# Will this change to a Trainium2 kernel pass its check?

The kernel runs 3 model parts in a row (dcn, ernie, nllbd) on the 8 cores of one Trainium2 chip. It is written with Tile and Bass and kept as a source tree under src/, which a build step joins into one file. The check builds it, runs it in the instruction-level simulator with the race detector on, and compares the outputs with a reference. The source before the change passes.

## The change

~~~diff
--- a/src/ernie/attention.py
+++ b/src/ernie/attention.py
@@ -16,17 +16,22 @@
         self.banks = scores, turned, mixed
         self.p, self.pt, self.mo = (k.new(f"{part.name}.{n}") for n in ("p", "pt", "mo"))
     def steps(self):
-        pending = None
-        for turn, s in enumerate(self.part.units):
-            now = (s, turn, self.exponents(s, turn, self.scores(s, turn)))
-            if pending:
-                self.mix(*pending)
-            pending = now
+        units = list(enumerate(self.part.units))
+        flight = []
+        for unit in units + [None, None]:
+            if unit:
+                flight.append([*unit, self.exponents(*unit, self.scores(*unit))])
+            out = self.product(*flight[-3][:2]) if len(flight) > 2 and flight[-3] else None
+            if len(flight) > 1 and flight[-2]:
+                self.flip(*flight[-2])
+            if out is not None:
+                self.keep(flight[-3][1], out)
+            if not unit:
+                flight.append(None)
             yield
-        self.mix(*pending)
         self.k.exchange.swap([(self.k[f"{self.part.name}.mp"][:], self.mo[:])])
         yield
-    def scores(self, s, turn):
+    def scores(self, turn, s):
         k, nc, tiles = self.k, self.k.nc, s // 2 + 1
         keys = k["ernie.kvall"][:, :, 0, :].rearrange("p j (t n) -> p t j n", n=c.KEYS)
         rows = k["ernie.q"][:, s].rearrange("p h n -> p (h n)")
@@ -41,24 +46,27 @@
                 nc.tensor.matmul(ps[:, n - 1], lhsT=k.ident[:], rhs=k["ernie.mask"][:, s % 2], start=False, stop=True)
             out.append(ps[:, :n].rearrange("p t j n -> p (t j n)"))
         return out
-    def exponents(self, s, turn, ps):
+    def exponents(self, turn, s, ps):
         p = self.p[:, turn % 3]
         out = [p[:, 4 * i : 4 * i + x.shape[1] // 128].rearrange("p t n -> p (t n)") for i, x in enumerate(ps)]
         softmax.exponents(self.k, ps, out, self.k["ernie.st"][:, s], self.k["ernie.tops"][:, s], c.SCALE)
         return out
-    def mix(self, s, turn, p):
-        k, nc, tiles = self.k, self.k.nc, s // 2 + 1
-        _, turned, mixed = self.banks
+    def flip(self, turn, s, p):
+        k, turned, tiles = self.k, self.banks[1], s // 2 + 1
         softmax.normalize(k, p, k["ernie.st"][:, s], k["ernie.tops"][:, s])
         pt = k.arena.bank(turned[turn % len(turned)], (128, c.KEY_TILES, 128), BF16, name="turn")
         for t in range(tiles):
-            nc.tensor.transpose(pt[:, t, :], self.p[:, turn % 3, t, :], k.ident[:])
-        flipped = self.pt[:, turn % 2, :tiles]
-        nc.scalar.copy(flipped, pt[:, :tiles])
+            k.nc.tensor.transpose(pt[:, t, :], self.p[:, turn % 3, t, :], k.ident[:])
+        k.nc.scalar.copy(self.pt[:, turn % 2, :tiles], pt[:, :tiles])
+    def product(self, turn, s):
+        k, mixed, tiles = self.k, self.banks[2], s // 2 + 1
         out = k.arena.bank(mixed[turn % len(mixed)], (128, 128), F32, name="mix")
         for t in range(tiles):
-            nc.tensor.matmul(out[:], lhsT=k["ernie.v"][:, t, :], rhs=flipped[:, t, :], start=t == 0, stop=t == tiles - 1)
+            w = self.pt[:, turn % 2, t, :]
+            k.nc.tensor.matmul(out[:], lhsT=k["ernie.v"][:, t, :], rhs=w, start=t == 0, stop=t == tiles - 1)
+        return out
+    def keep(self, s, out):
         at = s * c.ROWS - self.part.first
         mo = self.mo[:, :, at : at + c.ROWS]
-        nc.vector.tensor_copy(mo, out[:].rearrange("p (h n) -> p h n", n=c.ROWS))
+        self.k.nc.vector.tensor_copy(mo, out[:].rearrange("p (h n) -> p h n", n=c.ROWS))
 
--- a/src/nllbd/attention.py
+++ b/src/nllbd/attention.py
@@ -16,7 +16,7 @@
         if mask is not None:
             nc.tensor.matmul(s[:], lhsT=k.ident[: c.POS, : c.POS], rhs=mask, start=False, stop=True)
         softmax.exponents(k, [s[:]], [p[:, h, :n]], *_stats(k, step, h), c.SCALE)
-    fill("softmax")
+    fill(f"softmax {step}")
     for h in range(c.HEADS):
         softmax.normalize(k, [p[:, h, :n]], *_stats(k, step, h))
     mixed = k.arena.bank(banks[0], (128, c.POS), F32, name="mix")
--- a/src/nllbd/plan.py
+++ b/src/nllbd/plan.py
@@ -8,16 +8,16 @@
 OWN = ("b_q", "b_k", "b_cq", "b_ck", "b_up")
 BIAS_ROWS = ("b_v", "b_cv", "b_o", "b_co", "b_down")
 ROWS = 8 * len(NORMS) + 4 + 4
-SMALL = ("ck", "cv", "q", "k", "v", "o", "cq", "co")
-MEM, RUN = "nllbd.mem", "nllbd.run"
+SMALL = {"memory": ("ck", "cv"), "small": ("q", "k", "v", "o", "cq", "co")}
+MEM, RUN = "ernie.qkv", "nllbd.run"
 BUFFERS = [
-    ("nllbd.vec.rows", (ROWS, 128), BF16, "dcn.load", MEM),
+    ("nllbd.vec.rows", (ROWS, 128), BF16, "dcn.c1", MEM),
     ("nllbd.vec.cols", (128, ROWS), F32, "dcn.load", RUN),
     ("nllbd.rows", (1, len(BIAS_ROWS), 128), BF16, "dcn.load", RUN),
     ("nllbd.tq", (c.POS, 1), F32, "dcn.load", MEM),
     ("nllbd.tk", (c.POS, c.POS), F32, "dcn.load", MEM),
     ("nllbd.mask", (c.POS, c.POS), BF16, "dcn.load", RUN),
-    ("nllbd.mem.n", (128, c.MEM_TILES, 1024), BF16, "early.attn", MEM),
+    ("nllbd.mem.n", (128, c.MEM_TILES, 1024), BF16, "dcn.c1", MEM),
     ("nllbd.mem.t", (128, c.KT, c.MEM), BF16, MEM, MEM),
     ("nllbd.ck", (128, c.MEM), BF16, MEM, RUN),
     ("nllbd.cv", (128, c.MEM_TILES, c.OWN), BF16, MEM, RUN),
@@ -50,6 +50,8 @@
     w = lambda n: ins["nllbd_w_" + n].rearrange("(k p) n -> p k n", p=128)
     def whole(name, shape):
         return Load("nllbd." + name, shape, [(lambda t: t[:], w(name))])
-    small = [(lambda t, i=i: t[:, i], w(n)) for i, n in enumerate(SMALL)]
-    return [Load("nllbd.small", (8, 8, 128), small), whole("up", (8, c.HIDDEN)), whole("down", (32, 128))]
+    def several(load):
+        parts = [(lambda t, i=i: t[:, i], w(n)) for i, n in enumerate(SMALL[load])]
+        return Load("nllbd." + load, (len(parts), 8, 128), parts)
+    return [several("memory"), several("small"), whole("up", (8, c.HIDDEN)), whole("down", (32, 128))]
 
--- a/src/nllbd/proj.py
+++ b/src/nllbd/proj.py
@@ -6,7 +6,8 @@
 ACT = mybir.ActivationFunctionType
 ALU = mybir.AluOpType
 def small(k, name):
-    return k.stream.get("nllbd.small")[:, plan.SMALL.index(name)]
+    load = next(load for load, names in plan.SMALL.items() if name in names)
+    return k.stream.get("nllbd." + load)[:, plan.SMALL[load].index(name)]
 def heads(k, w, x, bias, out, bank):
     acc = Accumulators(k, [bank], x.shape[2], 1)
     project(k, acc, [0], [(w, 0, x, c.KT)])
--- a/src/schedule.py
+++ b/src/schedule.py
@@ -64,22 +64,21 @@
         early, late = ernie_config.EARLY, ernie_config.LATE
         qkv.own(k)
         qkv.peer(k)
+        k.nllbd_vec.turn(4)
+        nllbd_tables.mask(k)
+        steps(memory.run(k, [6, 7]))
+        k.stream.release("nllbd.memory")
         attention.values(k, 0)
-        memory.fetch(k, k.nc.sync)
-        nllbd_tables.fetch(k, k.nc.sync)
         rest = other_work(k, late)
         fill = lambda gap: steps(rest, FILL.get(gap, 0))
         front(k, early, fill)
-        k.nllbd_vec.turn(5)
-        nllbd_tables.mask(k)
-        steps(memory.run(k, [6, 7]))
         layer.run(k, [4, 5, 6, 7], fill)
         steps(rest)
-        done1 = k.done1
         store(k, 0, [(*k.done0, k.y0[:, :])], k.y0[:, :])
-        store(k, 1, [(*done1, k.y1[:, :]), (*k.done2, k.y1[:, :])], k.y1[:, :])
+        store(k, 1, [(*k.done1, k.y1[:, :]), (*k.done2, k.y1[:, :])], k.y1[:, :])
         k.exchange.finish()
-FILL = {"mo": 4, "x1": 2, "pp": 2, "over": 2, "m0": 5, "y0": 4, "norm c": 1, "m1": 4, "y1": 4, "norm m": 1, "hid": 5, "y2": 4}
+FILL = {"mo": 4, "x1": 2, "pp": 3, "over": 3}
+FILL |= {"m0": 3, "y0": 4, "norm c": 2, "softmax 1": 1, "m1": 5, "y1": 5, "norm m": 2, "hid": 6, "y2": 4}
 def steps(work, n=None):
     for _ in work if n is None else range(n):
         if n is not None:
@@ -94,7 +93,12 @@
     deep.first(k, 1, [4, 5])
     cross.layer(k, 1, [0, 1])
     k.stream.hold(k["dcn.x2o"])
-    k.stream.follow(ernie_plan.loads(k.ins, me) + nllbd_plan.loads(k.ins, me))
+    ernie, nllbd = ernie_plan.loads(k.ins, me), nllbd_plan.loads(k.ins, me)
+    k.stream.follow(ernie[:3])
+    memory.fetch(k, k.nc.sync)
+    k.stream.follow(nllbd[:1] + ernie[3:4])
+    nllbd_tables.fetch(k, k.nc.sync)
+    k.stream.follow(ernie[4:] + nllbd[1:])
     deep.second(k, 0, 2)
     cross.layer(k, 2, [0, 1])
     deep.second(k, 1, 3, lambda: norm.center(k, 6))
~~~

## Review

Nothing has been printed beyond the change itself. This look opens src/schedule.py to find out in what order the stages, loads, fetches and attention steps run around the moved lines.

~~~text
$ cat -n src/schedule.py | sed -n '1,80p'
1	from contextlib import ExitStack
2	from concourse import mybir
3	from src.common import consts, norms
4	from src.common.arena import Arena
5	from src.common.exchange import Exchange
6	from src.common.kernel import Kernel
7	from src.common.spmd import Core
8	from src.common.stream import SLOT, Stream
9	from src.dcn import config as dcn_config
10	from src.dcn import cross, deep, load, norm
11	from src.dcn import out as dcn_out
12	from src.dcn import plan as dcn_plan
13	from src.ernie import attention, mlp, oproj, qkv
14	from src.ernie import config as ernie_config
15	from src.ernie import out as ernie_out
16	from src.ernie import plan as ernie_plan
17	from src.ernie import tables as ernie_tables
18	from src.nllbd import config as nllbd_config
19	from src.nllbd import inputs, layer, memory
20	from src.nllbd import plan as nllbd_plan
21	from src.nllbd import tables as nllbd_tables
22	BF16 = mybir.dt.bfloat16
23	ET = mybir.EngineType
24	STAGES = [
25	    *("dcn.load", "dcn.c0", "dcn.d1", "dcn.c1", "dcn.d2", "dcn.d3", "ernie.qkv"),
26	    *("early.attn", "early.mlp", "nllbd.mem", "nllbd.run", "late.attn", "late.mlp"),
27	]
28	BESIDE = {
29	    "late.attn": {"early.attn", "early.mlp", "nllbd.mem", "nllbd.run"},
30	    "late.mlp": {"early.mlp", "nllbd.mem", "nllbd.run"},
31	}
32	RING = 27
33	def buffers():
34	    ring = [("ring", (128, RING * SLOT // 2), BF16, STAGES[0], STAGES[-1])]
35	    fixed = [(n, s, d, STAGES[0], STAGES[-1]) for n, s, d in consts.BUFFERS]
36	    return ring + fixed + dcn_plan.BUFFERS + ernie_plan.BUFFERS + nllbd_plan.BUFFERS
37	def shards():
38	    return dcn_config.shards() | ernie_config.shards() | nllbd_config.shards()
39	def run(tc, ins, outs):
40	    nc = tc.nc
41	    k = Kernel(tc, ins, outs)
42	    with ExitStack() as stack:
43	        k.arena = Arena(tc, STAGES, buffers(), BESIDE)
44	        k.arena.open(stack)
45	        k.y0 = nc.dram_tensor("y0_rank0", [1024, 1024], BF16)
46	        k.y1 = nc.dram_tensor("y1_rank0", [768, 1024], BF16)
47	        landing = dcn_plan.SHARED + ernie_plan.SHARED + nllbd_plan.SHARED
48	        for name in landing:
49	            k.new(name)
50	        shared = [k[n][:] for n in landing] + [k.y0[:, :], k.y1[:, :]]
51	        me = Core(nc.sync)
52	        load.vectors(k, nc.scalar)
53	        load.fetch(k, load.tiles(k), me, nc.sync)
54	        k.stream = Stream(tc, k.arena.sbuf_pool, k.arena.where["ring"], RING, nc.sync)
55	        k.stream.follow(dcn_plan.loads(ins, me))
56	        ernie_tables.fetch(k, me, nc.sync)
57	        consts.build(k)
58	        k.exchange = stack.enter_context(Exchange(tc, sems=48, shared=shared))
59	        norms.load_tables(k)
60	        stages(k, me)
61	def stages(k, me):
62	    with k.tc.manual_schedule(engines={ET.PE, ET.Activation, ET.DVE, ET.Pool, ET.SP}):
63	        first_layer(k, me)
64	        early, late = ernie_config.EARLY, ernie_config.LATE
65	        qkv.own(k)
66	        qkv.peer(k)
67	        attention.values(k, 0)
68	        memory.fetch(k, k.nc.sync)
69	        nllbd_tables.fetch(k, k.nc.sync)
70	        rest = other_work(k, late)
71	        fill = lambda gap: steps(rest, FILL.get(gap, 0))
72	        front(k, early, fill)
73	        k.nllbd_vec.turn(5)
74	        nllbd_tables.mask(k)
75	        steps(memory.run(k, [6, 7]))
76	        layer.run(k, [4, 5, 6, 7], fill)
77	        steps(rest)
78	        done1 = k.done1
79	        store(k, 0, [(*k.done0, k.y0[:, :])], k.y0[:, :])
80	        store(k, 1, [(*done1, k.y1[:, :]), (*k.done2, k.y1[:, :])], k.y1[:, :])
~~~

Line 24-32 give the stage order, the BESIDE table and RING = 27; memory work moves from after front to before attention.values. What do the rest of schedule.py, front and other_work, contain?

~~~text
$ cat -n src/schedule.py | sed -n '80,150p'
80	        store(k, 1, [(*done1, k.y1[:, :]), (*k.done2, k.y1[:, :])], k.y1[:, :])
81	        k.exchange.finish()
82	FILL = {"mo": 4, "x1": 2, "pp": 2, "over": 2, "m0": 5, "y0": 4, "norm c": 1, "m1": 4, "y1": 4, "norm m": 1, "hid": 5, "y2": 4}
83	def steps(work, n=None):
84	    for _ in work if n is None else range(n):
85	        if n is not None:
86	            next(work, None)
87	def first_layer(k, me):
88	    load.turn(k)
89	    k.tmp = k.new("dcn.tmp")
90	    k.dcn_vec.turn(6)
91	    k.dcn_vec.add("d3", "n", dcn_config.KT)
92	    cross.layer(k, 0, [0, 1])
93	    deep.first(k, 0, [2, 3])
94	    deep.first(k, 1, [4, 5])
95	    cross.layer(k, 1, [0, 1])
96	    k.stream.hold(k["dcn.x2o"])
97	    k.stream.follow(ernie_plan.loads(k.ins, me) + nllbd_plan.loads(k.ins, me))
98	    deep.second(k, 0, 2)
99	    cross.layer(k, 2, [0, 1])
100	    deep.second(k, 1, 3, lambda: norm.center(k, 6))
101	    norm.variance(k, 7)
102	    last = deep.Third(k, [0, 1, 4, 5])
103	    last.own()
104	    ernie_tables.build(k, 6)
105	    norm.finish(k)
106	    last.peer()
107	    norm.output(k, last.acc)
108	def other_work(k, part):
109	    yield from attention.Attention(k, part, [0, 1], [2], [3]).steps()
110	    yield from oproj.run(k, part, [0, 1])
111	    norms.load_tables(k)
112	    oproj.peer(k, part, 2)
113	    yield
114	    yield from mlp.up(k, part, [(2, 3), (0, 1)])
115	    yield from mlp.down(k, part, [[0, 1, 2, 3]] * 2)
116	    ernie_out.turn(k, part, [0, 1])
117	    k.done2 = ernie_out.send(k, part)
118	    k.stream.release(*("ernie." + n for n in ("o", "gate", "up", "down")))
119	    yield
120	def store(k, i, waits, gathered):
121	    k.exchange.on_rank0(waits, [ET.SP], lambda: k.nc.sync.dma_start(out=k.outs[i][:, :], in_=gathered))
122	def front(k, part, fill):
123	    steps(attention.Attention(k, part, [4, 5], [6], [7]).steps())
124	    fill("mo")
125	    steps(oproj.run(k, part, [4]))
126	    fill("x1")
127	    oproj.peer(k, part, 5)
128	    steps(mlp.up(k, part, [(6, 7), (4, 5)]))
129	    steps(mlp.down(k, part, [[6], [7]], lambda: fill("pp")))
130	    ernie_out.turn(k, part, [4])
131	    inputs.hand_over(k, k[part.name + ".out0"])
132	    k.done1 = ernie_out.send(k, part)
133	    steps(dcn_out.send(k, [6, 7]))
~~~

The stream is built at line 54 of src/schedule.py with a ring of 27 slots. How do get, release, hold and follow in src/common/stream.py order the loads and slots?

~~~text
$ cat -n src/common/stream.py | sed -n '1,80p'
1	import math
2	from concourse import mybir
3	from src.common.spmd import span
4	SLOT = 4 * 1024
5	def fetch(tc, engine, sem, moves, tiles):
6	    with tc.tile_critical(done={(sem, 16 * len(moves)): tiles}):
7	        for dst, src in moves:
8	            engine.dma_start(out=dst, in_=src).then_inc(sem, 16)
9	class Load:
10	    def __init__(self, name, shape, parts):
11	        self.name, self.shape, self.parts = name, shape, parts
12	        self.slots = -(-2 * math.prod(shape) // SLOT)
13	class Stream:
14	    def __init__(self, tc, pool, base, slots, engine):
15	        self.tc, self.pool, self.base, self.n, self.engine = tc, pool, base, slots, engine
16	        self.sems = [tc.alloc_semaphore(f"slot{i}") for i in range(slots)]
17	        self.loads, self.cursor = [], 0
18	        self.owner = [None] * slots
19	        self.tiles, self.at = {}, {}
20	    def take(self, load):
21	        at = self.cursor if self.cursor + load.slots <= self.n else 0
22	        if any(self.owner[at : at + load.slots]):
23	            return None
24	        self.owner[at : at + load.slots] = [load.name] * load.slots
25	        self.cursor = (at + load.slots) % self.n
26	        name, dtype = "w_" + load.name.replace(".", "_"), mybir.dt.bfloat16
27	        self.tiles[load.name] = self.pool.tile([128, *load.shape], dtype, name=name, offset=self.base + at * SLOT)
28	        self.at[load.name] = at
29	        return self.tiles[load.name]
30	    def issue(self, load, tile):
31	        moves = [(view(tile), src) for view, src in load.parts]
32	        fetch(self.tc, self.engine, self.sems[self.at[load.name]], moves, [tile])
33	    def follow(self, loads):
34	        self.loads += loads
35	        self.pump()
36	    def pump(self):
37	        while self.loads and (tile := self.take(self.loads[0])) is not None:
38	            self.issue(self.loads.pop(0), tile)
39	    def hold(self, tile):
40	        self.engine.keepalive_nop([self.engine.lower_ap(tile[:])])
41	    def get(self, name):
42	        assert name in self.tiles, f"{name} is not loaded: the ring is too small or out of order"
43	        return self.tiles[name]
44	    def both(self, name):
45	        return self.get(name + ".0"), self.get(name + ".1")
46	    def release(self, *names):
47	        for name in names:
48	            assert name in self.owner, name
49	            self.owner = [None if o == name else o for o in self.owner]
50	        self.pump()
51	def rows_own_first(core, w, half, cols):
52	    n = half // 128
53	    parts = []
54	    for i, start in enumerate(core.halves(half)):
55	        src = w[span(start, half), cols].rearrange("(k p) n -> p k n", p=128)
56	        parts.append((lambda t, i=i: t[:, i * n : (i + 1) * n, :], src))
57	    return parts
58	def halves(name, core, w, half, cols):
59	    for i, start in enumerate(core.halves(half)):
60	        src = w[span(start, half), cols].rearrange("(k p) n -> p k n", p=128)
61	        yield Load(f"{name}.{i}", (half // 128, cols.stop - cols.start), [(lambda t: t[:], src)])
~~~

The change reworks the steps of the attention part. What does src/ernie/attention.py hold before the change, including values and the callers of exponents?

~~~text
$ cat -n src/ernie/attention.py | sed -n '1,70p'
1	from concourse import mybir
2	from src.common import softmax
3	from src.ernie import config as c
4	F32, BF16 = mybir.dt.float32, mybir.dt.bfloat16
5	def values(k, bank):
6	    pt = k.arena.bank(bank, (128, c.KEY_TILES, c.DIM), BF16, name="turn")
7	    vt = k.new("ernie.vt")
8	    k.nc.scalar.copy(vt[:], k["ernie.kvall"][:, :, 1, :].rearrange("p j (t n) -> p t j n", n=c.KEYS))
9	    for t in range(c.KEY_TILES):
10	        k.nc.tensor.transpose(pt[:, t, :], vt[:, t].rearrange("p j n -> p (j n)"), k.ident[:])
11	    k.nc.vector.tensor_copy(k.new("ernie.v")[:], pt[:])
12	    k.new("ernie.st"), k.new("ernie.tops")
13	class Attention:
14	    def __init__(self, k, part, scores, turned, mixed):
15	        self.k, self.part = k, part
16	        self.banks = scores, turned, mixed
17	        self.p, self.pt, self.mo = (k.new(f"{part.name}.{n}") for n in ("p", "pt", "mo"))
18	    def steps(self):
19	        pending = None
20	        for turn, s in enumerate(self.part.units):
21	            now = (s, turn, self.exponents(s, turn, self.scores(s, turn)))
22	            if pending:
23	                self.mix(*pending)
24	            pending = now
25	            yield
26	        self.mix(*pending)
27	        self.k.exchange.swap([(self.k[f"{self.part.name}.mp"][:], self.mo[:])])
28	        yield
29	    def scores(self, s, turn):
30	        k, nc, tiles = self.k, self.k.nc, s // 2 + 1
31	        keys = k["ernie.kvall"][:, :, 0, :].rearrange("p j (t n) -> p t j n", n=c.KEYS)
32	        rows = k["ernie.q"][:, s].rearrange("p h n -> p (h n)")
33	        banks, out = self.banks[0], []
34	        for first in range(0, tiles, 4):
35	            n = min(4, tiles - first)
36	            at = banks[(first // 4 if tiles > 4 else turn) % len(banks)]
37	            ps = k.arena.bank(at, (128, 4, 4, c.KEYS), F32, name="score")
38	            last = first + n == tiles
39	            nc.tensor.matmul(ps[:, :n], lhsT=rows, rhs=keys[:, first : first + n], start=True, stop=not last)
40	            if last:
41	                nc.tensor.matmul(ps[:, n - 1], lhsT=k.ident[:], rhs=k["ernie.mask"][:, s % 2], start=False, stop=True)
42	            out.append(ps[:, :n].rearrange("p t j n -> p (t j n)"))
43	        return out
44	    def exponents(self, s, turn, ps):
45	        p = self.p[:, turn % 3]
46	        out = [p[:, 4 * i : 4 * i + x.shape[1] // 128].rearrange("p t n -> p (t n)") for i, x in enumerate(ps)]
47	        softmax.exponents(self.k, ps, out, self.k["ernie.st"][:, s], self.k["ernie.tops"][:, s], c.SCALE)
48	        return out
49	    def mix(self, s, turn, p):
50	        k, nc, tiles = self.k, self.k.nc, s // 2 + 1
51	        _, turned, mixed = self.banks
52	        softmax.normalize(k, p, k["ernie.st"][:, s], k["ernie.tops"][:, s])
53	        pt = k.arena.bank(turned[turn % len(turned)], (128, c.KEY_TILES, 128), BF16, name="turn")
54	        for t in range(tiles):
55	            nc.tensor.transpose(pt[:, t, :], self.p[:, turn % 3, t, :], k.ident[:])
56	        flipped = self.pt[:, turn % 2, :tiles]
57	        nc.scalar.copy(flipped, pt[:, :tiles])
58	        out = k.arena.bank(mixed[turn % len(mixed)], (128, 128), F32, name="mix")
59	        for t in range(tiles):
60	            nc.tensor.matmul(out[:], lhsT=k["ernie.v"][:, t, :], rhs=flipped[:, t, :], start=t == 0, stop=t == tiles - 1)
61	        at = s * c.ROWS - self.part.first
62	        mo = self.mo[:, :, at : at + c.ROWS]
63	        nc.vector.tensor_copy(mo, out[:].rearrange("p (h n) -> p h n", n=c.ROWS))
~~~

Attention.steps shows the old order; on the new loop the first None pass still sees the last three units, because None is appended only at the end. What constants do the config files of ernie, nllbd and dcn set for units, parts and sizes?

~~~text
$ grep -rnE '^([A-Z_, ]+) = |units|class Part|Part\(' src
src/ernie/config.py:2:STRIDE = 4
src/ernie/config.py:3:TOK = 192
src/ernie/config.py:4:TILE = 96
src/ernie/config.py:5:HALF = 512
src/ernie/config.py:6:KT = HALF // 128
src/ernie/config.py:7:HEADS = 8
src/ernie/config.py:8:DIM = 128
src/ernie/config.py:9:ROWS = 16
src/ernie/config.py:10:UNITS = TOK // ROWS
src/ernie/config.py:11:KEYS = 32
src/ernie/config.py:12:KEY_TILES = TOK // KEYS
src/ernie/config.py:13:HIDDEN = 768
src/ernie/config.py:14:MT = HIDDEN // 128
src/ernie/config.py:15:SCALE = 0.088388348
src/ernie/config.py:16:EPS = 1e-6
src/ernie/config.py:17:NEG = -(2.0**30)
src/ernie/config.py:19:class Part:
src/ernie/config.py:29:    def units(self):
src/ernie/config.py:31:EARLY = Part("early", 0, 48, 3, (48,))
src/ernie/config.py:32:LATE = Part("late", 48, 144, 1, (72, 72))
src/ernie/tables.py:8:ALU = mybir.AluOpType
src/ernie/mlp.py:5:ALU = mybir.AluOpType
src/ernie/mlp.py:6:ACT = mybir.ActivationFunctionType
src/ernie/plan.py:6:BOTH = (128, 2 * c.KT, c.TOK)
src/ernie/plan.py:7:QKV, ATTN = "ernie.qkv", "late.attn"
src/ernie/plan.py:8:BUFFERS = [
src/ernie/plan.py:32:SHARED = ["ernie.kvall"]
src/ernie/plan.py:34:    n, tiles, name = part.n, part.units[0] // 2 + 1, part.name
src/ernie/attention.py:20:        for turn, s in enumerate(self.part.units):
src/ernie/qkv.py:6:ALU = mybir.AluOpType
src/ernie/qkv.py:7:KV, STAT, Q, ROT = 4, 5, (6, 7, 0, 1), (2, 3)
src/ernie/oproj.py:5:ALU = mybir.AluOpType
src/nllbd/proj.py:6:ACT = mybir.ActivationFunctionType
src/nllbd/proj.py:7:ALU = mybir.AluOpType
src/nllbd/config.py:1:POS = 96
src/nllbd/config.py:2:PART = POS // 2
src/nllbd/config.py:3:KT = 8
src/nllbd/config.py:4:DIM = 64
src/nllbd/config.py:5:HEADS = 2
src/nllbd/config.py:6:OWN = HEADS * DIM
(105 lines in all)
~~~

The new loop calls flip, and so softmax.normalize, perhaps twice for one unit. What does src/common/softmax.py do in exponents and in normalize?

~~~text
$ cat -n src/common/softmax.py | sed -n '1,50p'
1	from concourse import mybir
2	ALU = mybir.AluOpType
3	ACT = mybir.ActivationFunctionType
4	AX = mybir.AxisListType
5	def exponents(k, scores, out, cols, parts, scale):
6	    nc, n = k.nc, len(scores)
7	    for i, s in enumerate(scores):
8	        nc.vector.tensor_reduce(parts[:, 0, i : i + 1], s, axis=AX.XY if len(s.shape) > 2 else AX.X, op=ALU.max)
9	    if n > 1:
10	        nc.vector.tensor_tensor(parts[:, 0, 0:1], parts[:, 0, 0:1], parts[:, 0, 1:2], op=ALU.max)
11	    nc.vector.tensor_scalar(cols[:, 0:1], parts[:, 0, 0:1], -scale, None, op0=ALU.mult)
12	    for i, s in enumerate(scores):
13	        nc.scalar.activation(out[i], s, ACT.Exp, bias=cols[:, 0:1], scale=scale, accum_out=parts[:, 1, i : i + 1])
14	def normalize(k, out, cols, parts):
15	    nc = k.nc
16	    if len(out) > 1:
17	        nc.vector.tensor_tensor(parts[:, 1, 0:1], parts[:, 1, 0:1], parts[:, 1, 1:2], op=ALU.add)
18	    nc.vector.reciprocal(cols[:, 1:2], parts[:, 1, 0:1])
19	    for o in out:
20	        nc.vector.tensor_scalar(o, o, cols[:, 1:2], None, op0=ALU.mult)
~~~

The early part starts at 0 with 48 columns and the late part at 48 with 144. Line 29 of src/ernie/config.py defines units. In which order does units list them, and with what counts?

~~~text
$ cat -n src/ernie/config.py | sed -n '17,45p'
17	NEG = -(2.0**30)
18	@dataclass(frozen=True)
19	class Part:
20	    name: str
21	    first: int
22	    n: int
23	    group: int
24	    tiles: tuple
25	    @property
26	    def span(self):
27	        return slice(self.first, self.first + self.n)
28	    @property
29	    def units(self):
30	        return list(reversed(range(self.first // ROWS, (self.first + self.n) // ROWS)))
31	EARLY = Part("early", 0, 48, 3, (48,))
32	LATE = Part("late", 48, 144, 1, (72, 72))
33	def shards():
34	    die = ("core_b", "hbm")
35	    out = {f"ernie_w_{n}": (None, "hbm") for n in ("q", "k", "v", "o")}
36	    out |= {f"ernie_w_{n}": (None, die) for n in ("gate", "up")}
37	    return out | {"ernie_w_down": (die, None)}
38	def rows_of(view, first, n, at):
39	    return view.rearrange("(n s) f -> n s f", s=STRIDE)[first : first + n, at, :].rearrange("n o f -> n (o f)")
~~~

Units run 2, 1, 0 for early and 11 down to 3 for late. With three units the passes give product of turns 0, 0, 1, so turn 2 (unit 0) is never kept in early.mo. Which lines of the library handle a read of memory that was not written, in Tile or in the simulator?

~~~text
$ grep -rnE '[Uu]ninit|[Uu]nwritten|not written|poison|no writer' lib/concourse
(library or docs, not printed)
~~~

The library was searched for unwritten reads just before. How does the swap in src/common/exchange.py read early.mo and send it to the peer?

~~~text
$ grep -rnE . src/common/exchange.py
1:from concourse import mybir
2:from src.common.routes import ENGINES, NODE, Route, engines_in, share
3:CHIP = [list(range(8))]
4:POOL = [mybir.EngineType.Pool]
5:class Exchange:
6:    def __init__(self, tc, sems, shared):
7:        self.tc = tc
8:        self.guard = tc.collective(replica_groups=CHIP, sems=sems, shared_outs=shared)
9:    def __enter__(self):
10:        self.c = self.guard.__enter__()
11:        self.free, self.open = list(self.c.sems), []
12:        return self
13:    def __exit__(self, *args):
14:        return self.guard.__exit__(*args)
15:    def _send(self, slot, plan, done=None):
16:        for arm in self.tc.SwitchCoreId(POOL, n=NODE):
17:            moves = plan(arm.logical % 8)
18:            if not moves:
19:                continue
20:            routes = [Route(arm, to) for to, *_ in moves]
21:            scale = 2 if any(len(engines_in(r.mask)) < ENGINES for r in routes) and len({m[0] for m in moves}) == 1 else 1
22:            engines = share([r.mask for r in routes], [m[3] // scale for m in moves])
23:            transfers = [r.transfer(m[1], m[2], e, slot) for r, m, e in zip(routes, moves, engines)]
24:            self.c.remote_dma_fused(transfers, local_sem=done)
25:    def _full(self, plan, landing, late):
26:        slot, done = self.free.pop(0), self.free.pop(0)
27:        self._send(slot, plan, done)
28:        self.c.wait_inc(slot, ENGINES, acquire=landing, expected_ns=late)
29:        self.open.append(done)
30:    def swap(self, pairs, late=3000):
31:        each = ENGINES // len(pairs)
32:        plan = lambda rank: [(rank ^ 1, dst, src, each) for dst, src in pairs]
33:        self._full(plan, [d for d, _ in pairs], late)
34:    def die(self, landing, source, late=3000):
35:        slot = self.free.pop(0)
36:        plan = lambda rank: [(rank ^ q, landing[:, q - 1], source(q), 5) for q in (1, 2, 3)]
37:        self._send(slot, plan)
38:        self.c.wait_inc(slot, 15, acquire=[landing], expected_ns=late)
39:    def gather_half(self, dst, src, late=3000):
40:        plan = lambda rank: [(2 * p + rank % 2, dst(rank // 2), src, 4) for p in range(4)]
(64 lines in all)
~~~

Exchange.swap sends all of mo to the peer. The moved memory work uses banks 4, 6 and 7 right after qkv.peer; which tiles and banks does src/ernie/qkv.py still hold at its end?

~~~text
$ cat -n src/ernie/qkv.py | sed -n '1,75p'
1	from concourse import mybir
2	from src.common import norms
3	from src.common.matmul import Accumulators, project
4	from src.ernie import config as c
5	F32 = mybir.dt.float32
6	ALU = mybir.AluOpType
7	KV, STAT, Q, ROT = 4, 5, (6, 7, 0, 1), (2, 3)
8	def own(k):
9	    k.new("ernie.gx"), k.new("ernie.sq")
10	    _scaled(k, 0, k["dcn.yo"][:, :, 64:])
11	    k.kv_acc = Accumulators(k, [KV], c.TOK, 2)
12	    k.q_acc = [Accumulators(k, [b], c.TOK, 2) for b in Q]
13	    _project(k, 0)
14	def _scaled(k, half, x):
15	    gx, sq = (k[n][:, half * c.KT : (half + 1) * c.KT, :] for n in ("ernie.gx", "ernie.sq"))
16	    norms.gain_and_square(k, x, gx, sq, lambda i: k.ernie_vec.col("g_a", half * c.KT + i))
17	def _project(k, half, kv=True, q=range(4)):
18	    first = half * c.KT
19	    how = dict(first=half == 0, last=half == 1)
20	    gx = k["ernie.gx"][:, first : first + c.KT]
21	    if kv:
22	        project(k, k.kv_acc, range(2), [(k.stream.get("ernie.kv"), first, gx, c.KT)], **how)
23	    for g in q:
24	        w = k.stream.get(f"ernie.q.{g // 2}")
25	        project(k, k.q_acc[g], range(2), [(w, first, gx, c.KT)], column=g % 2 * 2, **how)
26	def peer(k):
27	    nc = k.nc
28	    _scaled(k, 1, k["dcn.yp"][:])
29	    _project(k, 1, q=())
30	    r, tab = k.new("ernie.r"), k.new("ernie.tabr")
31	    ps = norms.column_sums(k, STAT, [k["ernie.sq"][:]], c.TOK)
32	    norms.rstd(k, r[:], ps[:], c.EPS, scale=1.0 / (2 * c.HALF))
33	    nc.vector.tensor_tensor(tab[:], k["ernie.tab"][:], norms.over(r[:], 2), op=ALU.mult)
34	    kv, copies, tmp = k.new("ernie.kv"), k.new("ernie.qs"), k.new("ernie.rope")
35	    nc.vector.tensor_tensor(kv[:, 1, :], k.kv_acc(1), r[:], op=ALU.mult)
36	    rope(k, kv[:, 0:1, :], k.kv_acc.tiles[0][:, 0:1, :], copies[:, 1, 0:1], tmp[:, 1, :, 0:1], ROT[1])
37	    k.stream.release("ernie.kv")
38	    kvall = k["ernie.kvall"]
39	    k.exchange.gather_half(lambda pair: kvall[:, pair], kv[:])
40	    q = k.new("ernie.q")
41	    for g in range(4):
42	        _project(k, 1, kv=False, q=(g,))
43	        out = q[:, :, 2 * g : 2 * g + 2, :].rearrange("p s h n -> p h s n")
44	        rope(k, out, k.q_acc[g].tiles[0][:], copies[:, g % 2], tmp[:, g % 2], ROT[g % 2])
45	    k.stream.release("ernie.q.0", "ernie.q.1")
46	def rope(k, out, raw, copy, tmp, bank):
47	    nc, tab, n = k.nc, k["ernie.tabr"], raw.shape[1]
48	    cos, sin = (norms.over(tab[:, i, :], n) for i in range(2))
49	    nc.scalar.copy(copy, raw)
50	    rot = k.arena.bank(bank, (128, n, c.TOK), F32, name="rot")
51	    for i in range(n):
52	        nc.tensor.matmul(rot[:, i, :], lhsT=k["ernie.turn"][:], rhs=copy[:, i, :], start=i == 0, stop=i == n - 1)
53	    a, b = tmp[:, 0], tmp[:, 1]
54	    nc.vector.tensor_tensor(a, raw, cos, op=ALU.mult)
55	    nc.vector.tensor_tensor(b, rot[:], sin, op=ALU.mult)
56	    if len(out.shape) == 4:
57	        a, b = (x.rearrange("p h (s n) -> p h s n", n=c.ROWS) for x in (a, b))
58	    nc.vector.tensor_tensor(out, a, b, op=ALU.add)
~~~

Bank use in src/ernie/qkv.py ends with reads inside peer, so banks 4, 6 and 7 have their last reads ahead of the memory work. Where in the library is check_uninitialized_reads described?

~~~text
$ grep -rnE '[Uu]ninitiali[sz]ed.?[Rr]ead|check_uninit|reads? (of )?(an )?(uninit|unwritten)|uninitialized (mem|data|tile|SBUF)|ninitReads' lib/concourse
(library or docs, not printed)
~~~

The search for the simulator option pointed to lib/concourse/bass_interp_rust.pyi, lines 453, 465 and 1131. What does the stub say around line 1131?

~~~text
$ cat -n lib/concourse/bass_interp_rust.pyi | sed -n '1125,1185p'
(library or docs, not printed)
~~~

The stub lines show that the executor of a core has shadow memories, has check_uninitialized_reads on by default and, for host access by name, can raise on bytes last written by another tile. The question settled here is the outcome of the new loop. Still open: exact arena offsets, which were not worked out, and the vectors and proj helpers.

## Verdict

1. The change delays Attention's product by one more turn, moves the nllbd memory work ahead of attention.values, splits the small load and reorders loads.
2. Before, src/ernie/attention.py 26 mixed the last pending unit before the swap at 27, so all of mo was written.
3. Now None is appended at the end of a pass. Early units are 2, 1, 0 (src/ernie/config.py 30). Pass 3 still sees turns 0, 1, 2: it repeats product of turn 0 and flip of turn 1. Pass 4 sees turns 1, 2, None: product of turn 1, flip of turn 2. Product and keep of turn 2 (unit 0) never run, so early.mo columns 0 to 15 stay unwritten. Late loses unit 3 likewise.
4. Exchange.swap (src/common/exchange.py 30 to 32) sends the whole of mo. bass_interp_rust.pyi 1131 has check_uninitialized_reads on by default; the read likely stops there. Weighs most.
5. The repeated flip also normalizes turn 1 twice (softmax.py 14 to 20): wrong values, but later to show.
6. Ring: memory takes 1 slot and small 3, within 27; slots are reused only after release (stream.py 22). Likely closed.
7. Banks 4, 6, 7: last reads stand in qkv.py 35 to 44, ahead of the memory work.

Forecast: bad read.

## The check

~~~text
tile_stack_dcn_ernie_nllbd.py: 37 modules, 1401 lines
E   concourse.bass_interp.WorkerFailure: Worker process crashed during simulation: 1 (exit code 1), 2 (exit code 1), 3 (exit code 1), 4 (exit code 1), 5 (exit code 1), 6 (exit code 1), 7 (exit code 1)
E   Worker 1 raised RuntimeError: Attempt to read data for sbuf tensor early_mo_2193 (id: 109) accessed memory that's potentially conflicting with
E     - dcn_x2p_101 (debug: Some(OpDebugInfo(OpDebugInfoData { op_name: None, tensorizer_id: None, filename: Some("tile_stack_dcn_ernie_nllbd.py"), lineno: Some(42), bass_funcname: Some("common_arena__Arena.sb"), kernel_name: Some("test_tile_stack_dcn_ernie_nllbd:timed_kernel"), 
E     - dcn_x3o_1246 (debug: Some(OpDebugInfo(OpDebugInfoData { op_name: None, tensorizer_id: None, filename: Some("tile_stack_dcn_ernie_nllbd.py"), lineno: Some(42), bass_funcname: Some("common_arena__Arena.sb"), kernel_name: Some("test_tile_stack_dcn_ernie_nllbd:timed_kernel"), 
E    [len(self.mem_ids) = 160]
E   caused by RuntimeError: in instruction I-2249: OpDebugInfo(OpDebugInfoData { op_name: None, tensorizer_id: None, filename: Some("tile_stack_dcn_ernie_nllbd.py"), lineno: Some(96), bass_funcname: Some("common_exchange__Exchange._send"), kernel_name: Some("test_tile_stack_dcn_ernie_nllbd:timed_kernel"), 
E   (The other workers' errors are in this exception's `raised`, and on stderr.)
1 failed
~~~

## Finding the cause

The verdict run showed worker 1 reading early_mo in Exchange._send over bytes of dcn_x2p and dcn_x3o, which fits the predicted missing unit. The question for this run is whether appending None before the product and flip of its pass leaves a kernel that passes.

The message names a read of early_mo in I-2249, issued by Exchange._send, that meets bytes last written through dcn_x2p and dcn_x3o. The new Attention.steps runs two passes with None after the units, but appends None to flight only at the end of a pass. Early has the units 2, 1, 0. The first None pass still finds turns 0, 1, 2, so it repeats product and keep of turn 0 and flip of turn 1. The second finds turns 1, 2, None, so it keeps turn 1 and flips turn 2. Turn 2, unit 0, is never kept, and columns 0 to 15 of early.mo stay unwritten when swap sends the whole tile. The lines "if not unit: flight.append(None)" at the end of the loop set it off.

~~~diff
--- a/src/ernie/attention.py
+++ b/src/ernie/attention.py
@@ -19,15 +19,12 @@
         units = list(enumerate(self.part.units))
         flight = []
         for unit in units + [None, None]:
-            if unit:
-                flight.append([*unit, self.exponents(*unit, self.scores(*unit))])
+            flight.append([*unit, self.exponents(*unit, self.scores(*unit))] if unit else None)
             out = self.product(*flight[-3][:2]) if len(flight) > 2 and flight[-3] else None
             if len(flight) > 1 and flight[-2]:
                 self.flip(*flight[-2])
             if out is not None:
                 self.keep(flight[-3][1], out)
-            if not unit:
-                flight.append(None)
             yield
         self.k.exchange.swap([(self.k[f"{self.part.name}.mp"][:], self.mo[:])])
         yield
~~~

Each unit is flipped once and kept once, so early.mo and late.mo are fully written before their swaps and the bad read is gone. The check likely passes; the arena offsets and the moved memory work remain less certain.

~~~text
tile_stack_dcn_ernie_nllbd.py: 37 modules, 1398 lines
Relative error of output 0 in the simulator: 4.282e-03
Relative error of output 1 in the simulator: 5.258e-03
Relative error of output 2 in the simulator: 6.212e-03
1 passed
~~~

The fix was run again with one part left out at a time (lines of the changed kernel):
- src/ernie/attention.py:22: needed; without it: E   concourse.bass_interp.WorkerFailure: Worker process crashed during simulation: 1 (exit code 1), 2 (exit code 1), 3 (exit code 1), 4 (exit code 1), 5 (exit code 1), 6 (exit code 1), 7 (exit code 1)
- src/ernie/attention.py:29: needed; without it: E   concourse.bass_interp.WorkerFailure: Worker process crashed during simulation: 1 (exit code 1), 2 (exit code 1), 4 (exit code 1), 6 (exit code 1), 8 (exit code 1)

## Why

In the changed src/ernie/attention.py, Attention.steps appended None to flight only at the end of a pass without a unit. The first such pass saw the same last three entries again: for the early units 2, 1, 0 it repeated product and keep of turn 0 and flip of turn 1, and the last pass kept turn 1. Unit 0 was never kept, so columns 0 to 15 of early.mo stayed unwritten when Exchange.swap sent the tile. The failing run names a read of early_mo over bytes of dcn_x2p and dcn_x3o. With None appended before product and flip, the check passed; leaving out either edit made it fail, with no tensor printed. In the failing run the swap of early.mo failed where one unit was never copied into mo, and in the passing run it held where all had been copied beforehand.

Read before the verdict: src/schedule.py:1-80, src/schedule.py:80-150, src/common/stream.py:1-80, src/ernie/attention.py:1-70, src/common/softmax.py:1-50, src/ernie/config.py:17-45, src/ernie/qkv.py:1-75, lib/concourse/bass_interp_rust.pyi:1125-1185.
